# Will this change to a Trainium2 kernel pass its check?

The kernel runs 3 model parts in a row (tinyllama, hgrn, minicpm2) on the 8 cores of one Trainium2 chip. It is written with Tile and Bass and kept as a source tree under src/, which a build step joins into one file. The check builds it, runs it in the instruction-level simulator with the race detector on, and compares the outputs with a reference. The source before the change passes.

## The change

~~~diff
--- a/src/common/arena.py
+++ b/src/common/arena.py
@@ -27,17 +27,17 @@
     "t_down": (RD, [128, 6, 2048], BF16),
     "h_yuf": (RA, [128, 3, 12, 192], BF16),
     "h_o": (RA + 13824, [96, 2, 1536], BF16),
-    "h_gate": (H0, [128, 12, 512], BF16),
+    "h_gate": (RB, [128, 12, 512], BF16),
     "h_up": (Y0, [128, 12, 512], BF16),
     "h_down": (X0, [128, 4, 1536], BF16),
-    "m_kraw": (RB, [128, 24, 5, 64], BF16),
+    "m_kraw": (H0, [128, 24, 5, 64], BF16),
     "m_qkv": (RB + 15360, [128, 12, 320], BF16),
     "kT": (RC, [128, 12, 640], BF16),
     "m_o": (RC + 15360, [64, 3, 1536], BF16),
     "m_v": (RD, [128, 24, 5, 64], BF16),
     "m_gate": (RA, [128, 12, 480], BF16),
     "m_up": (RA + 11520, [128, 12, 480], BF16),
-    "m_down": (RB, [128, 4, 1536], BF16),
+    "m_down": (H0, [128, 4, 1536], BF16),
     "xt": (X0, [128, 3, 2048], BF16),
     "hT": (H0, [128, 16, 384], BF16),
     "junk": (Y0, [128, 2048], BF16),
@@ -129,9 +129,8 @@
 }
 _ALL = "rx txr ps ident ones onesf identf half eps parity vec diag rb sq txs stat ms rtok txp txw tg th tw tu hid hx zf tf keep zu trail zy ty ts raw2 h_yuf bias"
 USED = {
-    "first": f"{_ALL} xt t_kv t_qkv t_o t_gate t_up t_down h_o h_gate h_up h_down m_kraw m_v vraw g0 causal trig own junk ss rs hT qk turned v qkT rope nmx e esum rcp pT x1",
-    "second": f"{_ALL} rxa h_o h_gate h_up h_down m_kraw m_qkv m_v m_o m_gate m_up m_down kT own2 own2g x2 xs xr trig3 qblk pick x3 h3 sq3 r3 x4 diag24 rb24 qkv3 new3 rope3 knew vexp p3 top3 diag3 pT3 mixT tg3 th3 tw3 tu3 hid3 tx3",
-    "third": "rx ps ident x4 y2 rows2",
+    "first": f"{_ALL} xt t_kv t_qkv t_o t_gate t_up t_down h_o h_up h_down m_kraw vraw g0 causal trig own junk ss rs hT qk turned v qkT rope nmx e esum rcp pT x1",
+    "second": f"{_ALL} rxa h_o h_gate h_up h_down m_kraw m_qkv m_v m_o m_gate m_up m_down kT own2 own2g x2 xs xr trig3 qblk pick x3 h3 sq3 r3 x4 diag24 rb24 qkv3 new3 rope3 knew vexp p3 top3 diag3 pT3 mixT tg3 th3 tw3 tu3 hid3 tx3 y2 rows2",
 }
 def open_all(nc, base, psum):
     return SimpleNamespace(ps=psum, **{name: nc.alloc_sbuf_tensor_at(name, shape, dtype, offset=base + at) for name, (at, shape, dtype) in TABLE.items()})
--- a/src/hgrn/plan.py
+++ b/src/hgrn/plan.py
@@ -9,9 +9,10 @@
 def o(k):
     w = k.ins["hgrn_w_o"]
     stream.fetch(k, 7, [(k.m.h_o[:, i, 768 * h : 768 * h + 768], w[96 * i : 96 * i + 96, 768 * h : 768 * h + 768]) for i in range(2) for h in range(2)])
-def gate_up(k, *after):
+def up(k):
+    stream.fetch(k, 9, stream.quarters(k.m.h_up, k.ins["hgrn_w_mup"], 12))
+def gate(k, *after):
     stream.fetch(k, 8, stream.quarters(k.m.h_gate, k.ins["hgrn_w_mgate"], 12), *after)
-    stream.fetch(k, 9, stream.quarters(k.m.h_up, k.ins["hgrn_w_mup"], 12))
 def down(k, *after):
     w, t = k.ins["hgrn_w_mdown"], k.m.h_down
     stream.fetch(k, 10, [(t[:, :, c : c + 384], blocks(w[:, c : c + 384], 0, 4)) for c in range(0, 1536, 384)], *after)
--- a/src/schedule.py
+++ b/src/schedule.py
@@ -93,8 +93,9 @@
     t_plan.down(k, (s.kv, 34), exchange.arrived(k, 3))
     h_plan.gates(k, (s.fD, n.d))
     h_plan.o(k)
-    h_plan.gate_up(k)
+    h_plan.up(k)
     h_plan.down(k)
+    m_plan.keys(k)
     for c in range(2):
         steps = t_feed.hidden(k, c, n.u, 2 + c, lambda: n.at["rb", c])
         steps[2:2] = [root(k, n, c, 16, 8, 2048, c)]
@@ -103,7 +104,7 @@
             steps += [close.step(k, 0, 4, 32, lambda: n.at["summed"], n.at)]
         n.d = pipeline.run(n.d, steps)
         n.u += 6
-        gated = n.d
+        n.at["gated"] = n.d
         def y0(q, na):
             n.a = na
             if c and q == 1:
@@ -115,8 +116,6 @@
         exchange.scatter(k, 4 + c, m.txr[:, 0:3072].rearrange("p (s f) -> p s f", s=8), s.sentr[0])
         exchange.let_go(k, 2 + c)
     n.at["fed"] = n.a
-    m_plan.keys(k, (s.fD, gated))
-    m_plan.values(k, (s.fA, n.a), exchange.arrived(k, 5))
 def gate(k, n, c, extra):
     rx, arrived = exchange.view(k, 6 + c, 384), exchange.arrived(k, 6 + c)
     gates.gain(k, c, rx, arrived, n.at["fed"])
@@ -145,6 +144,10 @@
         exchange.let_go(k, 6 + c)
     def merged(c):
         return merge.mixed(k, c, 8 + c, 48, lambda: n.at["summed"], 2 + c)
+    h_plan.gate(k, (s.fD, n.at["gated"]), exchange.arrived(k, 7))
+    m_plan.values(k, (s.fA, n.at["fed"]))
+    m_plan.qkv(k)
+    m_plan.o(k)
     turn_keys(range(4))
     mix(0)
     turn_keys(range(4, 6))
@@ -153,30 +156,30 @@
     gate(k, n, 1, [merged(0)])
     turn_keys(range(6, 9))
     mix(1)
-    mixed = (s.fA, n.a), (s.eD, n.d)
     sums(k, n, 0, 96, 3, 5, 32)
+    m_plan.small(k)
+    m_plan.gate(k, (s.fA, n.a), (s.eD, n.d), exchange.arrived(k, 11))
     merge.prepare(k, 1)
     turn_keys(range(9, 12))
     turned = n.a
+    m_plan.up(k, exchange.arrived(k, 12))
+    m_plan.down(k, (s.eA, turned))
     warm.up(k, 4)
-    steps = h_feed.hidden(k, 0, n.u, 10, lambda: n.at["rb", 0])
-    steps[2:2] = [root(k, n, 0, 48, None, 1536, 4)]
-    steps[4:4] = [spread(k, n, 0, 4)]
     n.d = pipeline.run(n.d, [merged(1)])
     sums(k, n, 1, 96, 3, 6, 32)
     merge.residual(k, n.d)
-    n.d = pipeline.run(n.d, [*steps, root(k, n, 1, 48, None, 1536, 5), spread(k, n, 1, 5)])
-    n.u += 4
     enter.clear(k)
-    m_plan.small(k)
-    m_plan.qkv(k, exchange.arrived(k, 7))
-    m_plan.o(k)
-    m_plan.gate(k, *mixed, exchange.arrived(k, 11))
-    m_plan.up(k, exchange.arrived(k, 12))
-    m_plan.down(k)
+    steps = h_feed.hidden(k, 0, n.u, 10, lambda: n.at["rb", 0])
+    n.d = pipeline.run(n.d, [*steps[:2], root(k, n, 0, 48, None, 1536, 4), steps[2], spread(k, n, 0, 4), steps[3]])
+    root(k, n, 1, 48, None, 1536, 5)()
+    n.d = pipeline.run(n.d, steps[4:5], 0)
+    spread(k, n, 1, 5)()
+    n.d = pipeline.run(n.d, steps[5:6], 0)
     n.d = h_feed.last(k, n.d, 11, n.at["rb", 1])
     pool.wait_ge(s.eD, n.d)
     exchange.gather(k, 12, m.tx3[:, 0], s.sent3)
+    n.d = pipeline.run(n.d, steps[6:], 0)
+    n.u += 4
     minicpm2(k, n, y1d, turned)
 def minicpm2(k, n, y1d, turned):
     m, s, pool = k.m, k.s, k.nc.gpsimd
@@ -232,9 +235,9 @@
     exchange.gather(k, 14, m.tx3[:, 0], s.sent3)
     closed(0)
     closed(1)
-def third(k, n):
+    n.d = m_feed.close(k, n.d)
+def settle(k):
     s, pool = k.s, k.nc.gpsimd
-    n.d = m_feed.close(k, n.d)
     for sem, v in (
         *zip(s.arr, (80, 64, 64, 48, 16)),
         *zip(s.free, (64, 48, 48, 48)),
@@ -257,9 +260,8 @@
     store0()
     with section(k, "second", y1d):
         second(k, n, y1d)
+        settle(k)
         sp.wait_ge(s.root1, 56)
         sp.wait_ge(s.home, 64)
     store1()
-    with section(k, "third", []):
-        third(k, n)
 
~~~

## Review

The diff moves h_gate, m_kraw and m_down in the arena, drops the third section and reorders weight fetches. Which offsets do RA, RB, RC, RD, H0, Y0 and X0 have, and which table entries share their bytes?

~~~text
$ cat -n src/common/arena.py | sed -n '1,80p'
1	from types import SimpleNamespace
2	from concourse import mybir
3	F32, BF16 = mybir.dt.float32, mybir.dt.bfloat16
4	EPS = 1e-6
5	RA, RB, RC, RD = (24576 * i for i in range(4))
6	RAT, RBT, RDT = RA + 23040, RB + 23040, RD + 15360
7	RXS, RX = 4, 6144
8	RX0 = 4 * 24576
9	TXR = RX0 + RXS * RX
10	X0 = TXR + 9216
11	H0 = X0 + 12288
12	Y0 = H0 + 15360
13	W0 = Y0 + 12288
14	E0 = W0 + 16896
15	C0 = E0 + 8448
16	Z0 = C0 + 12928
17	BYTES = Z0 + 1280
18	HT, WT = H0 + 12288, W0 + 13824
19	TABLE = {
20	    "rx": (RX0, [128, RXS, 3072], BF16),
21	    "txr": (TXR, [128, 4608], BF16),
22	    "t_qkv": (RA, [128, 16, 384], BF16),
23	    "t_o": (RA + 12288, [128, 16, 256], BF16),
24	    "t_gate": (RB, [128, 16, 704], BF16),
25	    "t_up": (RC, [128, 16, 704], BF16),
26	    "t_kv": (RD, [128, 2, 16, 64], BF16),
27	    "t_down": (RD, [128, 6, 2048], BF16),
28	    "h_yuf": (RA, [128, 3, 12, 192], BF16),
29	    "h_o": (RA + 13824, [96, 2, 1536], BF16),
30	    "h_gate": (H0, [128, 12, 512], BF16),
31	    "h_up": (Y0, [128, 12, 512], BF16),
32	    "h_down": (X0, [128, 4, 1536], BF16),
33	    "m_kraw": (RB, [128, 24, 5, 64], BF16),
34	    "m_qkv": (RB + 15360, [128, 12, 320], BF16),
35	    "kT": (RC, [128, 12, 640], BF16),
36	    "m_o": (RC + 15360, [64, 3, 1536], BF16),
37	    "m_v": (RD, [128, 24, 5, 64], BF16),
38	    "m_gate": (RA, [128, 12, 480], BF16),
39	    "m_up": (RA + 11520, [128, 12, 480], BF16),
40	    "m_down": (RB, [128, 4, 1536], BF16),
41	    "xt": (X0, [128, 3, 2048], BF16),
42	    "hT": (H0, [128, 16, 384], BF16),
43	    "junk": (Y0, [128, 2048], BF16),
44	    "qk": (Y0, [128, 3, 5, 64], F32),
45	    "turned": (Y0 + 3840, [128, 3, 5, 64], BF16),
46	    "v": (Y0 + 5760, [128, 3, 64], BF16),
47	    "qkT": (Y0 + 6144, [128, 3, 384], BF16),
48	    "e": (Y0 + 8448, [128, 3, 384], BF16),
49	    "rope": (W0, [128, 2, 4, 160], F32),
50	    "own": (W0 + 5120, [96, 4, 256], BF16),
51	    "pT": (W0 + 7168, [128, 3, 384], BF16),
52	    "hid": (W0, [128, 6, 384], BF16),
53	    "tg": (W0 + 7680, [128, 2, 192], F32),
54	    "th": (W0 + 9216, [128, 2, 192], F32),
55	    "tw": (W0 + 10752, [128, 2, 192], F32),
56	    "tu": (W0 + 12288, [128, 2, 192], F32),
57	    "x1": (W0 + 13824, [128, 2, 384], F32),
58	    "rxa": (W0 + 3072, [128, 2304], BF16),
59	    "hx": (RDT, [128, 2, 12, 192], BF16),
60	    "zf": (W0, [96, 2, 192], F32),
61	    "tf": (W0 + 1536, [96, 2, 192], F32),
62	    "keep": (W0 + 3072, [96, 2, 192], F32),
63	    "zu": (W0 + 4608, [96, 2, 192], F32),
64	    "trail": (W0 + 6144, [96, 2, 2, 192], F32),
65	    "zy": (W0 + 9216, [96, 2, 192], F32),
66	    "ty": (W0 + 10752, [96, 2, 192], F32),
67	    "ts": (RAT, [96, 2, 2, 192], BF16),
68	    "raw2": (E0, [128, 2, 3, 96], BF16),
69	    "own2": (E0 + 1152, [128, 2, 3, 96], F32),
70	    "own2g": (E0 + 3456, [128, 2, 3, 96], F32),
71	    "x2": (E0 + 5760, [128, 2, 3, 96], F32),
72	    "xs": (E0 + 8064, [128, 3, 24], F32),
73	    "ident": (C0, [128, 128], BF16),
74	    "ones": (C0 + 256, [128, 128], BF16),
75	    "causal": (C0 + 512, [128, 128], BF16),
76	    "identf": (C0 + 768, [128, 128], F32),
77	    "onesf": (C0 + 1280, [128, 128], F32),
78	    "half": (C0 + 1792, [128, 1], F32),
79	    "eps": (C0 + 1824, [128, 1], F32),
80	    "parity": (C0 + 1856, [8, 2], F32),
~~~

The offsets are set in lines 5 to 17: m_kraw, 24*5*64*2 = 15360 bytes, moves from RB to H0, where hT lies, and fills H0 to Y0; h_gate, 12288 bytes, moves to RB, where t_gate lies. Which later entries are placed at H0, HT, RB or RBT?

~~~text
$ cat -n src/common/arena.py | sed -n '81,145p'
81	    "vraw": (C0 + 1888, [64, 128], BF16),
82	    "vec": (C0 + 2144, [128, 64], F32),
83	    "g0": (C0 + 2400, [128, 16], BF16),
84	    "trig": (C0 + 2432, [128, 2, 3, 32], BF16),
85	    "ss": (C0 + 2816, [128, 4], F32),
86	    "rs": (C0 + 2848, [128, 8], F32),
87	    "nmx": (C0 + 2880, [128, 12], F32),
88	    "esum": (C0 + 2944, [128, 12], F32),
89	    "rcp": (C0 + 3008, [128, 12], F32),
90	    "txp": (C0 + 3072, [128, 2, 384], BF16),
91	    "txw": (C0 + 4608, [96, 2, 512], BF16),
92	    "txs": (C0 + 6656, [1, 2, 192], F32),
93	    "stat": (C0 + 8192, [8, 2, 192], F32),
94	    "ms": (C0 + 9728, [96, 2, 2], F32),
95	    "rtok": (C0 + 9760, [96, 2, 2], F32),
96	    "bias": (C0 + 9792, [96, 2], F32),
97	    "rb": (C0 + 9824, [128, 2, 192], F32),
98	    "sq": (C0 + 11360, [128, 384], BF16),
99	    "diag": (C0 + 12128, [96, 2, 96], F32),
100	    "xr": (RDT, [128, 8, 72], F32),
101	    "x3": (RDT + 2304, [128, 288], BF16),
102	    "h3": (RDT + 2880, [128, 288], BF16),
103	    "x4": (RDT + 3456, [128, 288], F32),
104	    "qkv3": (RDT + 4608, [24, 5, 64], F32),
105	    "rows2": (RDT + 4608, [24, 1536], BF16),
106	    "new3": (RDT + 5888, [24, 5, 64], BF16),
107	    "rope3": (RDT + 6560, [24, 4, 128], F32),
108	    "qblk": (WT, [128, 940], BF16),
109	    "pT3": (WT + 1888, [128, 5, 72], BF16),
110	    "mixT": (WT + 2624, [64, 3, 24], BF16),
111	    "pick": (WT + 2784, [24, 72], BF16),
112	    "p3": (HT, [72, 641], BF16),
113	    "tg3": (HT + 1312, [128, 96], F32),
114	    "th3": (HT + 1696, [128, 96], F32),
115	    "tw3": (HT + 2080, [128, 96], F32),
116	    "tu3": (HT + 2464, [128, 96], F32),
117	    "hid3": (HT + 2848, [128, 4, 24], BF16),
118	    "tx3": (RBT, [128, 2, 288], BF16),
119	    "vexp": (RBT + 1152, [72, 128], BF16),
120	    "sq3": (Z0, [128, 288], BF16),
121	    "y2": (Z0, [128, 288], BF16),
122	    "diag3": (Z0 + 576, [72, 72], BF16),
123	    "knew": (Z0 + 736, [128, 12], BF16),
124	    "trig3": (Z0 + 768, [24, 2, 32], BF16),
125	    "top3": (Z0 + 896, [72, 8], F32),
126	    "r3": (Z0 + 928, [24, 4], F32),
127	    "diag24": (Z0 + 960, [24, 24], F32),
128	    "rb24": (Z0 + 1056, [128, 2, 24], F32),
129	}
130	_ALL = "rx txr ps ident ones onesf identf half eps parity vec diag rb sq txs stat ms rtok txp txw tg th tw tu hid hx zf tf keep zu trail zy ty ts raw2 h_yuf bias"
131	USED = {
132	    "first": f"{_ALL} xt t_kv t_qkv t_o t_gate t_up t_down h_o h_gate h_up h_down m_kraw m_v vraw g0 causal trig own junk ss rs hT qk turned v qkT rope nmx e esum rcp pT x1",
133	    "second": f"{_ALL} rxa h_o h_gate h_up h_down m_kraw m_qkv m_v m_o m_gate m_up m_down kT own2 own2g x2 xs xr trig3 qblk pick x3 h3 sq3 r3 x4 diag24 rb24 qkv3 new3 rope3 knew vexp p3 top3 diag3 pT3 mixT tg3 th3 tw3 tu3 hid3 tx3",
134	    "third": "rx ps ident x4 y2 rows2",
135	}
136	def open_all(nc, base, psum):
137	    return SimpleNamespace(ps=psum, **{name: nc.alloc_sbuf_tensor_at(name, shape, dtype, offset=base + at) for name, (at, shape, dtype) in TABLE.items()})
138	D, A, R = (0, 3, "fD", "eD"), (3, 3, "fA", "eA"), (6, 2, "fR", "eR")
139	def place(k, ring, t):
140	    return bank(k.m, ring[0] + t % ring[1])
141	def bank(m, i, dtype=F32):
142	    t = m.ps[:, i * 512 : (i + 1) * 512]
143	    return t if dtype == F32 else t.bitcast(dtype)
~~~

HT is H0 + 12288, so p3, tg3, th3, tw3, tu3 and hid3 now lie under m_kraw's last 3072 bytes. Which order does the schedule give the fetches and readers?

~~~text
$ cat -n src/schedule.py | sed -n '1,78p'
1	from types import SimpleNamespace
2	from src.common import consts, exchange, norm, pipeline, rows, warm
3	from src.common.arena import R
4	from src.common.section import section
5	from src.hgrn import feed as h_feed
6	from src.hgrn import gates, merge
7	from src.hgrn import mix as h_mix
8	from src.hgrn import plan as h_plan
9	from src.hgrn.config import TURNS
10	from src.minicpm2 import attend as m_attend
11	from src.minicpm2 import enter, keys
12	from src.minicpm2 import feed as m_feed
13	from src.minicpm2 import plan as m_plan
14	from src.minicpm2 import project as m_project
15	from src.tinyllama import attend, close, embed
16	from src.tinyllama import feed as t_feed
17	from src.tinyllama import mix as t_mix
18	from src.tinyllama import plan as t_plan
19	from src.tinyllama import project
20	ROWS0 = [192 * j + 96 * h for h in range(2) for j in range(2)]
21	ROWS1 = [96 * j for j in range(3)]
22	def sums(k, n, c, width, blocks, sqd, sent):
23	    n.a = n.at["summed"] = norm.sums(k, c, n.a, width, blocks, (k.s.sqd, sqd), sent)
24	def root(k, n, c, got, owners, d, r):
25	    def run():
26	        n.a = norm.root(k, c, n.a, got, owners, d, r)
27	    return run
28	def spread(k, n, c, r):
29	    def run():
30	        n.a = n.at["rb", c] = norm.spread(k, c, n.a, r)
31	    return run
32	def attention(k, n):
33	    m, s, pool = k.m, k.s, k.nc.gpsimd
34	    consts.matrices(k)
35	    t_plan.x(k)
36	    t_plan.qkv(k)
37	    t_plan.small(k)
38	    t_plan.o(k)
39	    t_plan.gate_up(k, 0)
40	    t_plan.gate_up(k, 1)
41	    t_plan.gate_up(k, 2, exchange.arrived(k, 1))
42	    consts.first(k)
43	    embed.pack(k)
44	    n.d = consts.vectors(k, embed.run(k, 0))
45	    seen, exped, turned = {}, {}, {}
46	    def step(u):
47	        if u < 12:
48	            n.a = exped[u] = attend.scores(k, u, n.a, seen[u // 4], turned.get(u - 3))
49	        if 1 <= u < 13:
50	            attend.weigh(k, u - 1, exped[u - 1])
51	        if 2 <= u < 14:
52	            on_d = u % 2 == 0
53	            attend.turn(k, u - 2, n.d if on_d else n.a)
54	            n.d, n.a = n.d + on_d, n.a + (not on_d)
55	            turned[u - 2] = (s.eD, n.d) if on_d else (s.eA, n.a)
56	        if u >= 3:
57	            free = (s.mixed, 2) if u >= 11 else (s.late, 2) if u >= 5 else None
58	            attend.mix(k, u - 3, turned[u - 3], free)
59	    warm.up(k, 7)
60	    for t in range(2):
61	        project.fill(k, t, t, 2 * t + 2)
62	    for t in range(2):
63	        project.drain(k, t, t)
64	        n.d = seen[t] = project.flip(k, t, n.d)
65	    n.a = 2
66	    project.fill_late(k, 2, 6, lambda b: step(b // 4) if b % 4 == 3 else None)
67	    for u in range(4, 15):
68	        step(u)
69	        if u == 4:
70	            project.scale_late(k, 2)
71	        if u == 5:
72	            project.turn(k, 2, (s.late, 2))
73	        if u == 6:
74	            n.d = seen[2] = project.flip(k, 2, n.d)
75	        if u == 10:
76	            attend.collect(k, 8, 0, 192, 0, 0)
77	            attend.collect(k, 8, 192, 256, 1, 0)
78	            pool.wait_ge(s.mixed, 1)
~~~

Which lines of the first and second section stand around the moved fetches of h_gate, m_kraw and m_v, and which semaphores guard them before the change?

~~~text
$ cat -n src/schedule.py | sed -n '79,158p'
79	            exchange.gather(k, 0, m.txp[:, 0], s.sent[0])
80	    attend.collect(k, 12, 256, 384, 1, 64)
81	    pool.wait_ge(s.mixed, 3)
82	    exchange.gather(k, 1, m.txp[:, 1], s.sent[1])
83	    warm.up(k, 8, (s.mixed, 3))
84	def tinyllama(k, n):
85	    m, s, pool = k.m, k.s, k.nc.gpsimd
86	    attention(k, n)
87	    for c in range(2):
88	        n.d = t_mix.run(k, c, n.d, exchange.view(k, c, 384), exchange.arrived(k, c), 16, n.at["summed"])
89	        pool.wait_ge(s.pay, 1 + c)
90	        exchange.gather(k, 2 + c, m.txp[:, c], s.sent[c])
91	        exchange.let_go(k, c)
92	        sums(k, n, c, 192, 2, 1 + c, 0)
93	    t_plan.down(k, (s.kv, 34), exchange.arrived(k, 3))
94	    h_plan.gates(k, (s.fD, n.d))
95	    h_plan.o(k)
96	    h_plan.gate_up(k)
97	    h_plan.down(k)
98	    for c in range(2):
99	        steps = t_feed.hidden(k, c, n.u, 2 + c, lambda: n.at["rb", c])
100	        steps[2:2] = [root(k, n, c, 16, 8, 2048, c)]
101	        steps[4:4] = [spread(k, n, c, c)]
102	        if c:
103	            steps += [close.step(k, 0, 4, 32, lambda: n.at["summed"], n.at)]
104	        n.d = pipeline.run(n.d, steps)
105	        n.u += 6
106	        gated = n.d
107	        def y0(q, na):
108	            n.a = na
109	            if c and q == 1:
110	                sums(k, n, 0, 192, 2, 3, 16)
111	            return n.a
112	        n.d, n.a = t_feed.down(k, c, n.d, n.a, n.u, 16 * c, y0)
113	        pool.wait_ge(s.eD, n.d)
114	        pool.wait_ge(s.eA, n.a)
115	        exchange.scatter(k, 4 + c, m.txr[:, 0:3072].rearrange("p (s f) -> p s f", s=8), s.sentr[0])
116	        exchange.let_go(k, 2 + c)
117	    n.at["fed"] = n.a
118	    m_plan.keys(k, (s.fD, gated))
119	    m_plan.values(k, (s.fA, n.a), exchange.arrived(k, 5))
120	def gate(k, n, c, extra):
121	    rx, arrived = exchange.view(k, 6 + c, 384), exchange.arrived(k, 6 + c)
122	    gates.gain(k, c, rx, arrived, n.at["fed"])
123	    h_plan.own(k, c, rx, arrived)
124	    steps = gates.steps(k, c, lambda: n.at["rb", c])
125	    steps[1:1] = [root(k, n, c, 32, 6, 1536, 2 + c)]
126	    steps[3:3] = [spread(k, n, c, 2 + c)]
127	    n.d = pipeline.run(n.d, [*steps, *extra])
128	def first(k, n, y0d):
129	    tinyllama(k, n)
130	    gates.biases(k)
131	    row = [rows.step(k, c, 512, ROWS0, lambda c=c: (k.s.eD, n.at["y", c]), 0, y0d[c], k.s.root0) for c in range(2)]
132	    gate(k, n, 0, [row[0], close.step(k, 1, 5, 32, lambda: n.at["summed"], n.at), row[1]])
133	    sums(k, n, 1, 192, 2, 4, 16)
134	def second(k, n, y1d):
135	    m, s, pool = k.m, k.s, k.nc.gpsimd
136	    def turn_keys(pairs):
137	        for j in pairs:
138	            n.a = keys.pair(k, j, n.a)
139	    def mix(c):
140	        n.d, n.a = h_mix.run(k, c, n.d, n.a, (s.sentr[0], 32))
141	        pool.wait_ge(s.eD, n.d)
142	        pool.wait_ge(s.eA, n.a)
143	        pool.wait_ge(s.raw[c], 16)
144	        exchange.scatter(k, 8 + c, m.txr[:, 2304 * c : 2304 * c + 2304].rearrange("p (s f) -> p s f", s=8), s.sentr[c])
145	        exchange.let_go(k, 6 + c)
146	    def merged(c):
147	        return merge.mixed(k, c, 8 + c, 48, lambda: n.at["summed"], 2 + c)
148	    turn_keys(range(4))
149	    mix(0)
150	    turn_keys(range(4, 6))
151	    merge.prepare(k, 0)
152	    warm.up(k, 6)
153	    gate(k, n, 1, [merged(0)])
154	    turn_keys(range(6, 9))
155	    mix(1)
156	    mixed = (s.fA, n.a), (s.eD, n.d)
157	    sums(k, n, 0, 96, 3, 5, 32)
158	    merge.prepare(k, 1)
~~~

Lines 96 to 119 fetched h_gate, h_up and h_down without explicit wait, and keys and values waited for fD at gated and fA at n.a. In the h plan, o, gate, up and down go through stream.fetch with slot numbers 7 to 10. Which engine issues a fetch, and how do its waits and its loaded count work?

~~~text
$ cat -n src/common/stream.py | sed -n '1,30p'
1	DMAS = (0, 4, 4, 4, 4, 8, 4, 4, 4, 4, 4, 4, 4, 4, 4, 4, 4, 4)
2	def fetch(k, n, parts, *after, later=0):
3	    sp = k.nc.sync
4	    assert len(parts) == DMAS[n]
5	    for i, (out, in_) in enumerate(parts):
6	        for w in after if i == later else ():
7	            sp.wait_ge(*w)
8	        sp.dma_start(out=out, in_=in_).then_inc(k.s.ld[n], 16)
9	def loaded(k, n):
10	    return k.s.ld[n], 16 * DMAS[n]
11	def blocks(w, first, count, p=128):
12	    return w[first : first + count * p, :].rearrange("(k p) n -> p k n", p=p)
13	def quarters(tile, w, nb):
14	    n = nb // 4
15	    return [(tile[:, n * i : n * i + n], blocks(w, 128 * n * i, n)) for i in range(4)]
16	def halves(tile, w, nb):
17	    n = nb // 2
18	    return [(tile[:, n * i : n * i + n], blocks(w, 128 * n * i, n)) for i in range(2)]
~~~

h_gate is read by h_feed.hidden and h_feed.last, and m_kraw must be gone from H0 before hid3 and others are written. Which lines of the hgrn feed name HT tiles, and which ring and semaphores does hidden use?

~~~text
$ cat -n src/hgrn/feed.py | sed -n '1,40p'
1	from src.common import exchange, ffn, stream
2	from src.common.arena import D
3	from src.hgrn.config import NB, STEPS, TURNS, block, unit_place
4	def hidden(k, c, u, piece, rb, ring=D):
5	    m, s = k.m, k.s
6	    rx = exchange.view(k, piece, 288)
7	    pairs = [(*[lambda b, t=t, j=j: t[:, b, 128 * j : 128 * j + 128] for t in (m.h_gate, m.h_up)], 128, None) for j in range(STEPS)]
8	    hid = lambda j: m.hid[:, j, 192 * c : 192 * c + 192]
9	    ready = [exchange.arrived(k, piece), stream.loaded(k, 8), stream.loaded(k, 9)]
10	    return ffn.hidden(k, u, pairs, lambda b: block(rx, b), NB, (m.rb[:, c], lambda: (s.eA, rb())), hid, ready, ring)
11	def down(k, c, na, u, sent, turns=TURNS):
12	    m, s = k.m, k.s
13	    hid = lambda i: m.hid[:, i, 192 * c : 192 * c + 192]
14	    weights = lambda i, b: m.h_down[:, i, 128 * b : 128 * b + 128]
15	    parts = m.txr[:, 2304 * c : 2304 * c + 2304]
16	    return ffn.down(k, 0, na, turns, STEPS, hid, weights, lambda p: unit_place(parts, p), [(s.hid, u), stream.loaded(k, 10)], (s.sentr[c], sent), both=False)[1]
17	def last(k, nd, piece, rb):
18	    m, s = k.m, k.s
19	    rx = exchange.view(k, piece, 288)
20	    x = lambda b: rx[:, 2 * (b // 3) + 1, 96 * (b % 3) + 72 : 96 * (b % 3) + 96]
21	    gate, up = (lambda b, j, t=t: t[:, b, 128 * j : 128 * j + 128] for t in (m.h_gate, m.h_up))
22	    nd = ffn.thin(k, nd, 0, NB, x, gate, up, (m.rb[:, 1, 168:192], (s.eA, rb)), [exchange.arrived(k, piece), stream.loaded(k, 8), stream.loaded(k, 9)])
23	    weights = lambda i, b: m.h_down[:, i, 128 * b : 128 * b + 128]
24	    return ffn.thin_sums(k, nd, STEPS, lambda i: m.hid3[:, i, :], weights, m.tx3[:, 0], [(s.tn, 3), stream.loaded(k, 10)])
~~~

The fetch of m_down at H0 waits for eA at turned, the last key turn. What reads m_kraw in keys.pair, which semaphore marks the end of that read, and which PSUM ring does it use?

~~~text
$ cat -n src/minicpm2/keys.py | sed -n '1,40p'
1	from concourse import mybir
2	from src.common import stream
3	from src.common.arena import BF16, bank
4	from src.minicpm2.config import BLK
5	ACTF = mybir.ActivationFunctionType
6	def pair(k, j, na):
7	    nc, m, s = k.nc, k.m, k.s
8	    pt = bank(m, 3 + na % 3, BF16)[:, 0:640]
9	    nc.tensor.wait_ge(*stream.loaded(k, 11))
10	    nc.tensor.wait_ge(s.eA, na - 2)
11	    for i in range(BLK):
12	        for half in range(2):
13	            op = nc.tensor.transpose(pt[64 * half : 64 * half + 64, 128 * i : 128 * i + 128], m.m_kraw[:, 2 * j + half, i, :], m.ident[:])
14	    op.then_inc(s.fA, 1)
15	    nc.scalar.wait_ge(s.fA, na + 1)
16	    nc.scalar.activation(out=m.kT[:, j, :], in_=pt, func=ACTF.Copy).then_inc(s.eA, 1)
17	    return na + 1
~~~

keys.pair reads m_kraw on the tensor engine and ends with eA, so eA at turned covers m_down. The counts of the split pipeline are an open hazard. The split of the run puts last between steps[5] and steps[6:] of hidden. How does ffn.hidden use the count given, the temporaries and the semaphores, and does any pair depend on the step positions?

~~~text
$ cat -n src/common/ffn.py | sed -n '1,80p'
1	from concourse import mybir
2	from src.common.arena import D, bank, place
3	ALU, ACTF = mybir.AluOpType, mybir.ActivationFunctionType
4	def _gate(k, u, n, tok, hid):
5	    nc, m, s, w = k.nc, k.m, k.s, u % 2
6	    nc.vector.wait_ge(s.th, u + 1)
7	    nc.vector.scalar_tensor_tensor(out=m.tw[0:n, w, 0:tok], in0=m.th[0:n, w, 0:tok], scalar=1.0, in1=m.tg[0:n, w, 0:tok], op0=ALU.add, op1=ALU.mult).then_inc(s.tw, 1)
8	    nc.vector.wait_ge(s.tw, u + 1)
9	    nc.vector.scalar_tensor_tensor(out=hid, in0=m.tw[0:n, w, 0:tok], scalar=0.5, in1=m.tu[0:n, w, 0:tok], op0=ALU.mult, op1=ALU.mult).then_inc(s.hid, 1)
10	def hidden(k, u0, pairs, x, nb, rb, hid, ready, ring=D):
11	    nc, m, s = k.nc, k.m, k.s
12	    tok, banks, f, e = rb[0].shape[1], ring[1], getattr(s, ring[2]), getattr(s, ring[3])
13	    def step(q):
14	        (*weights, n, loaded), (j, i) = pairs[q // 2], divmod(q, 2)
15	        u, w = u0 + j, (u0 + j) % 2
16	        def fill(t):
17	            for wait in ready if q == 0 else ():
18	                nc.tensor.wait_ge(*wait)
19	            if i == 0 and loaded:
20	                nc.tensor.wait_ge(*loaded)
21	            if t >= banks:
22	                nc.tensor.wait_ge(e, t - banks + 1)
23	            for b in range(nb):
24	                op = nc.tensor.matmul(place(k, ring, t)[0:n, 0:tok], weights[i](b), x(b), start=b == 0, stop=b == nb - 1)
25	            op.then_inc(f, 1)
26	        def drain(t):
27	            nc.vector.wait_ge(f, t + 1)
28	            if q == 0:
29	                nc.vector.wait_ge(*rb[1]())
30	            if i and u >= 2:
31	                nc.vector.wait_ge(s.hid, u - 1)
32	            nc.vector.tensor_tensor(out=(m.tg, m.tu)[i][0:n, w, 0:tok], in0=place(k, ring, t)[0:n, 0:tok], in1=rb[0][0:n], op=ALU.mult).then_inc(e, 1)
33	            if i == 0:
34	                nc.scalar.wait_ge(e, t + 1)
35	                if u >= 2:
36	                    nc.scalar.wait_ge(s.tw, u - 1)
37	                nc.scalar.activation(out=m.th[0:n, w, 0:tok], in_=m.tg[0:n, w, 0:tok], func=ACTF.Tanh, scale=0.5).then_inc(s.th, 1)
38	            elif j:
39	                _gate(k, u - 1, pairs[j - 1][2], tok, hid(j - 1))
40	            if q == 2 * len(pairs) - 1:
41	                nc.vector.wait_ge(e, t + 1)
42	                _gate(k, u, n, tok, hid(j))
43	        return fill, drain
44	    return [step(q) for q in range(2 * len(pairs))]
45	def down(k, nd, na, pairs, steps, hid, weights, out, ready, sent, between=lambda q, na: na, both=True):
46	    nc, m, s = k.nc, k.m, k.s
47	    for w in ready:
48	        nc.tensor.wait_ge(*w)
49	    for q, pair in enumerate(pairs):
50	        on_d = both and q % 2 == 0
51	        t = nd if on_d else na
52	        nd, na = nd + on_d, na + (not on_d)
53	        ps = bank(m, t % 3 + (0 if on_d else 3))[:, 0:384].rearrange("p (j t) -> p j t", j=2)
54	        nc.tensor.wait_ge(s.eD if on_d else s.eA, t - 2)
55	        for j, block in enumerate(pair):
56	            for i in range(steps):
57	                op = nc.tensor.matmul(ps[:, j, :], weights(i, block), hid(i), start=i == 0, stop=i == steps - 1, skip_group_check=True)
58	        op.then_inc(s.fD if on_d else s.fA, 1)
59	        to = out(pair)
60	        if len(to.shape) == 4:
61	            ps = ps.rearrange("p j (h t) -> p j h t", h=2)
62	        if on_d:
63	            nc.vector.wait_ge(s.fD, t + 1)
64	            if q == 0:
65	                nc.vector.wait_ge(*sent)
66	            nc.vector.tensor_copy(out=to, in_=ps).then_inc(s.eD, 1)
67	        else:
68	            nc.scalar.wait_ge(s.fA, t + 1)
69	            if q <= 1:
70	                nc.scalar.wait_ge(*sent)
71	            nc.scalar.activation(out=to, in_=ps, func=ACTF.Copy).then_inc(s.eA, 1)
72	        na = between(q, na)
73	    return nd, na
74	def thin(k, nd, r, nb, x, gate, up, rb, ready):
75	    nc, m, s = k.nc, k.m, k.s
76	    ps = bank(m, nd % 3)[:, 0:192].rearrange("p (i m t) -> p i m t", i=2, m=4)
77	    nc.tensor.wait_ge(s.eD, nd - 2)
78	    for w in ready:
79	        nc.tensor.wait_ge(*w)
80	    for i, weights in enumerate((gate, up)):
~~~

The same split calls pipeline.run with a third argument of 0. What does that argument mean, and in which order does run place fills and drains and count the D ring?

~~~text
$ cat -n src/common/pipeline.py | sed -n '1,40p'
1	LAG = 3
2	def run(nd, steps, lag=LAG):
3	    behind = []
4	    for step in steps:
5	        if callable(step):
6	            step()
7	            continue
8	        fill, drain = step
9	        fill(nd)
10	        behind.append((drain, nd))
11	        nd += 1
12	        if len(behind) > lag:
13	            drain, t = behind.pop(0)
14	            drain(t)
15	    for drain, t in behind:
16	        drain(t)
17	    return nd
~~~

root and spread for column 1 move between steps. Which semaphores and tiles do norm.sums, norm.root and norm.spread use, and which counts do they expect from other increments?

~~~text
$ cat -n src/common/norm.py | sed -n '1,80p'
1	from concourse import mybir
2	from src.common import exchange
3	from src.common.arena import bank
4	ALU, ACTF = mybir.AluOpType, mybir.ActivationFunctionType
5	def sums(k, c, na, n, blocks, ready, sent):
6	    nc, m, s = k.nc, k.m, k.s
7	    ps = bank(m, 3 + na % 3)[0:1, 0:n]
8	    nc.tensor.wait_ge(*ready)
9	    nc.tensor.wait_ge(s.eA, na - 2)
10	    for i in range(blocks):
11	        op = nc.tensor.matmul(ps, m.ones[:, 0:1], m.sq[:, i * n : (i + 1) * n], start=i == 0, stop=i == blocks - 1)
12	    op.then_inc(s.fA, 1)
13	    nc.scalar.wait_ge(s.fA, na + 1)
14	    nc.scalar.wait_ge(s.sents[c], sent)
15	    nc.scalar.activation(out=m.txs[:, c, 0:n], in_=ps, func=ACTF.Copy).then_inc(s.eA, 1)
16	    nc.gpsimd.wait_ge(s.eA, na + 1)
17	    exchange.share(k, c, n)
18	    return na + 1
19	def root(k, c, na, got, owners, d, r):
20	    nc, m, s = k.nc, k.m, k.s
21	    ps = bank(m, 3 + na % 3)[0:96, 0:2]
22	    nc.tensor.wait_ge(s.stat[c], got)
23	    nc.tensor.wait_ge(s.eA, na - 2)
24	    if owners:
25	        for h in range(2):
26	            op = nc.tensor.matmul(ps[:, h : h + 1], m.stat[0:owners, c, 96 * h : 96 * h + 96], m.onesf[0:owners, 0:1], start=h == 0, stop=h == 1, skip_group_check=True)
27	    else:
28	        op = nc.tensor.matmul(ps, m.stat[:, c, 0:96], m.parity[:], start=True, stop=True)
29	    op.then_inc(s.fA, 1)
30	    nc.scalar.wait_ge(s.fA, na + 1)
31	    nc.scalar.activation(out=m.ms[:, c], in_=ps, func=ACTF.Identity, scale=1.0 / d, bias=m.eps[0:96]).then_inc(s.eA, 1)
32	    nc.gpsimd.wait_ge(s.eA, na + 1)
33	    nc.gpsimd.tensor_tensor(out=m.rtok[:, c], in0=m.ms[:, c], in1=m.half[0:96].to_broadcast([96, 2]), op=ALU.pow).then_inc(s.powd, 1)
34	    nc.vector.wait_ge(s.powd, r + 1)
35	    for h in range(2):
36	        op = nc.vector.tensor_scalar(out=m.diag[:, h, :], in0=m.identf[0:96, 0:96], scalar1=m.rtok[:, c, h : h + 1], scalar2=None, op0=ALU.mult)
37	    op.then_inc(s.dgd, 1)
38	    return na + 1
39	def spread(k, c, na, r):
40	    nc, m, s = k.nc, k.m, k.s
41	    ps = bank(m, 3 + na % 3)[:, 0:192]
42	    nc.tensor.wait_ge(s.dgd, r + 1)
43	    nc.tensor.wait_ge(s.eA, na - 2)
44	    for h in range(2):
45	        op = nc.tensor.matmul(ps[:, 96 * h : 96 * h + 96], m.onesf[0:96, :], m.diag[:, h, :], start=h == 0, stop=h == 1, skip_group_check=True)
46	    op.then_inc(s.fA, 1)
47	    nc.scalar.wait_ge(s.fA, na + 1)
48	    nc.scalar.activation(out=m.rb[:, c], in_=ps, func=ACTF.Copy).then_inc(s.eA, 1)
49	    return na + 1
~~~

m_kraw moves to H0, where hT lies. Which lines of src name hT, rows2 or third?

~~~text
$ grep -rnE 'm\.hT|rows2|third|s\.fin|\bfin\b|tile_critical|store1|store0|schedule' src
src/main.py:3:from src import schedule
src/main.py:19:        schedule.run(k, y0d, y1d, lambda: store.rows0(k, outs[0], y0d), lambda: store.rows1(k, outs[1], y1d))
src/main.py:20:        nc.sync.dma_start(out=outs[2][:, :], in_=k.m.rows2[:])
src/minicpm2/feed.py:35:        v.tensor_copy(out=m.rows2[:, 128 * first : 128 * (first + n)], in_=pt).then_inc(s.eD, 1)
src/schedule.py:235:def third(k, n):
src/schedule.py:249:def run(k, y0d, y1d, store0, store1):
src/schedule.py:257:    store0()
src/schedule.py:262:    store1()
src/schedule.py:263:    with section(k, "third", []):
src/schedule.py:264:        third(k, n)
src/common/section.py:6:    with k.tc.tile_critical(name=name, done=done):
src/common/section.py:9:        for engine, sem in zip(engines, k.s.fin):
src/common/arena.py:105:    "rows2": (RDT + 4608, [24, 1536], BF16),
src/common/arena.py:134:    "third": "rx ps ident x4 y2 rows2",
src/common/sems.py:20:    s.fin = [tc.alloc_semaphore(f"fin{i}") for i in range(5)]
src/tinyllama/project.py:37:    return k.nc.tensor.matmul(ps[:, 0:384], m.hT[:, b, t * 128 : t * 128 + 128], m.t_qkv[:, b, :], start=b == 0, stop=b == NB - 1, skip_group_check=True)
src/tinyllama/embed.py:31:            out = m.hT[:, 8 * half : 8 * half + 8, t * 128 : t * 128 + 128]
~~~

hT is named as an output at embed.py line 31 and read at project.py line 37 by PE. Which semaphores and engines do thin and thin_sums use, and can last sit between steps 5 and 6 of hidden without a count of eD or tn being met early?

~~~text
$ cat -n src/common/ffn.py | sed -n '74,130p'
74	def thin(k, nd, r, nb, x, gate, up, rb, ready):
75	    nc, m, s = k.nc, k.m, k.s
76	    ps = bank(m, nd % 3)[:, 0:192].rearrange("p (i m t) -> p i m t", i=2, m=4)
77	    nc.tensor.wait_ge(s.eD, nd - 2)
78	    for w in ready:
79	        nc.tensor.wait_ge(*w)
80	    for i, weights in enumerate((gate, up)):
81	        for j in range(4):
82	            for b in range(nb):
83	                op = nc.tensor.matmul(ps[:, i, j, :], weights(b, j), x(b), start=b == 0, stop=b == nb - 1, skip_group_check=True)
84	    op.then_inc(s.fD, 1)
85	    v4 = lambda t: t[:].rearrange("p (m t) -> p m t", m=4)
86	    scale = rb[0].unsqueeze(1).to_broadcast([128, 4, 24])
87	    nc.vector.wait_ge(*rb[1])
88	    nc.vector.wait_ge(s.fD, nd + 1)
89	    nc.vector.tensor_tensor(out=v4(m.tg3), in0=ps[:, 0], in1=scale, op=ALU.mult).then_inc(s.tn, 1)
90	    nc.scalar.wait_ge(s.tn, 3 * r + 1)
91	    nc.scalar.activation(out=m.th3[:], in_=m.tg3[:], func=ACTF.Tanh, scale=0.5).then_inc(s.ta, 1)
92	    nc.vector.tensor_tensor(out=v4(m.tu3), in0=ps[:, 1], in1=scale, op=ALU.mult).then_inc(s.eD, 1)
93	    nc.vector.wait_ge(s.ta, r + 1)
94	    nc.vector.scalar_tensor_tensor(out=m.tw3[:], in0=m.th3[:], scalar=1.0, in1=m.tg3[:], op0=ALU.add, op1=ALU.mult).then_inc(s.tn, 1)
95	    nc.vector.wait_ge(s.tn, 3 * r + 2)
96	    nc.vector.wait_ge(s.eD, nd + 1)
97	    nc.vector.scalar_tensor_tensor(out=m.hid3[:].rearrange("p m t -> p (m t)"), in0=m.tw3[:], scalar=0.5, in1=m.tu3[:], op0=ALU.mult, op1=ALU.mult).then_inc(s.tn, 1)
98	    return nd + 1
99	def thin_sums(k, nd, steps, hid, weights, tx, ready, sent=None):
100	    nc, m, s = k.nc, k.m, k.s
101	    ps = bank(m, nd % 3)[:, 0:288]
102	    nc.tensor.wait_ge(s.eD, nd - 2)
103	    for w in ready:
104	        nc.tensor.wait_ge(*w)
105	    for b in range(12):
106	        for i in range(steps):
107	            op = nc.tensor.matmul(ps[:, 24 * b : 24 * b + 24], weights(i, b), hid(i), start=i == 0, stop=i == steps - 1, skip_group_check=True)
108	    op.then_inc(s.fD, 1)
109	    nc.vector.wait_ge(s.fD, nd + 1)
110	    if sent:
111	        nc.vector.wait_ge(*sent)
112	    nc.vector.tensor_copy(out=tx, in_=ps).then_inc(s.eD, 1)
113	    return nd + 1
~~~

The bytes of HT hold p3, tg3, th3, tw3, tu3 and hid3; thin writes there after fD (ffn.py 88).

## Verdict

1. m_kraw moves to H0, h_gate to RB and m_down to H0; keys loses its waits, values loses arrived(5), hidden is split around last, and third joins second.
2. m_kraw replaces hT, which PE reads (project.py 37). SP waits fD n.d at schedule.py 94 first, and PE order covers hT. The risk that weighs most is its last 3072 bytes under p3 and tg3 to hid3 (HT). thin writes there after fD (ffn.py 88), which follows the key turns on PE.
3. h_gate, m_qkv and m_o replace t_gate and t_up: fD at gated precedes them on SP. m_v: fA at fed plus arrived(7). m_gate: fA and eD after mix(1). m_down: eA at turned, after the m_kraw reads (keys.py 13-16); it ends at HT.
4. The split keeps eD, hid and tw in order on DVE. root(1) rewrites the shared diag after drain 0 has waited for rb 0 (ffn.py 29), hence after spread(0). last uses tiles (tg3 to hid3) and tn that the hgrn hidden steps do not use.

Forecast: passes.

## The check

~~~text
tile_stack_tinyllama_hgrn_minicpm2.py: 37 modules, 1643 lines
Relative error of output 0 in the simulator: 4.099e-03
Relative error of output 1 in the simulator: 5.728e-03
Relative error of output 2 in the simulator: 5.608e-03
1 passed
~~~

## What the pass rests on

The changed kernel passed, as forecast, with errors up to 5.728e-03. m_down's move out of RB keeps h_gate's bytes until hidden's last fills. Where does the library raise RaceCondition and the potentially conflicting message?

~~~text
$ grep -rnE 'RaceCondition|potentially conflicting' lib/concourse
(library or docs, not printed)
~~~

Which lines of schedule.py now name m_plan.down, m_plan.up, the hidden steps and the rest fills that read h_gate after piece 12 is sent?

~~~text
$ grep -rnE 'm_plan\.|steps\[|rest\[|fill\(|gather\(k, 1[234]|enter\.run' src/schedule.py
61:        project.fill(k, t, t, 2 * t + 2)
98:    m_plan.keys(k)
101:        steps[2:2] = [root(k, n, c, 16, 8, 2048, c)]
102:        steps[4:4] = [spread(k, n, c, c)]
124:    steps[1:1] = [root(k, n, c, 32, 6, 1536, 2 + c)]
125:    steps[3:3] = [spread(k, n, c, 2 + c)]
148:    m_plan.values(k, (s.fA, n.at["fed"]))
149:    m_plan.qkv(k)
150:    m_plan.o(k)
160:    m_plan.small(k)
161:    m_plan.gate(k, (s.fA, n.a), (s.eD, n.d), exchange.arrived(k, 11))
165:    m_plan.up(k, exchange.arrived(k, 12))
166:    m_plan.down(k, (s.eA, turned))
173:    n.d = pipeline.run(n.d, [*steps[:2], root(k, n, 0, 48, None, 1536, 4), steps[2], spread(k, n, 0, 4), steps[3]])
175:    n.d = pipeline.run(n.d, steps[4:5], 0)
177:    n.d = pipeline.run(n.d, steps[5:6], 0)
180:    exchange.gather(k, 12, m.tx3[:, 0], s.sent3)
181:    n.d = pipeline.run(n.d, steps[6:], 0)
197:    def fill(*turns):
199:            rest[t][0](t)
202:            rest[t][1](t)
205:    n.d, n.a = enter.run(k, n.d, n.a, 0, lambda: fill(0))
208:    fill(1, 2)
214:    fill(3, 4)
219:    fill(5)
223:    exchange.gather(k, 13, m.tx3[:, 1], s.sent4)
225:    fill(6, 7)
231:    n.d, n.a = enter.run(k, n.d, n.a, 1, lambda: None, rest_of_down)
235:    exchange.gather(k, 14, m.tx3[:, 0], s.sent3)
~~~

schedule.py 166 fetches m_down after arrived 12, while fills at 181, 205, 208, 214 and 225 still read h_gate. Does placing m_down back at RB bring a failure?

The choice of H0 for m_down keeps the bytes of h_gate, now at RB, free of later fetches. SP fetches m_down (schedule.py 166) once arrived 12 and eA at turned are met, but no wait holds it behind the last h_gate reads on the tensor engine, in steps[6:] (line 181) and the rest fills (205 to 225). With m_down at RB again, both tiles cover the same 12288 bytes, so the DMA writes over a gate weight still in use: an unordered write beside reads, and later fills that find foreign bytes.

~~~diff
--- a/src/common/arena.py
+++ b/src/common/arena.py
@@ -37,7 +37,7 @@
     "m_v": (RD, [128, 24, 5, 64], BF16),
     "m_gate": (RA, [128, 12, 480], BF16),
     "m_up": (RA + 11520, [128, 12, 480], BF16),
-    "m_down": (H0, [128, 4, 1536], BF16),
+    "m_down": (RB, [128, 4, 1536], BF16),
     "xt": (X0, [128, 3, 2048], BF16),
     "hT": (H0, [128, 16, 384], BF16),
     "junk": (Y0, [128, 2048], BF16),
~~~

The build should accept it; the run should stop with RaceCondition between the m_down DMA on SP and a matmul on the tensor engine that reads h_gate, or, less likely, with the conflicting-bytes read check on h_gate.

~~~text
tile_stack_tinyllama_hgrn_minicpm2.py: 37 modules, 1643 lines
E   concourse.bass_interp.WorkerRaceCondition: Worker process crashed during simulation: 1 (exit code 1), 2 (exit code 1), 3 (exit code 1), 4 (exit code 1), 5 (exit code 1), 6 (exit code 1)
E   Worker 1 raised bass_rust.RaceCondition: Single-core race (core 0)
E   WRITE(timed_kernel/m_down_118) without proper synchronization with prior op READ(timed_kernel/h_gate_108) which is PE instruction #1539, but this WRITE is only synchronized with PE instructions through #1458. The current op is SDMA packets on HWDGE queue of SP (qSPDynamicHW) engines 0,1,2,3,4,5,6,7,8,9,10,11,12,13,14,15 (#86 on engine 0).
E   Prior Instruction I-3788 :  PE Matmult wait:S[ld9]>=64 out=[dt.float32@banks_set+3072:[[4096, 128], [1, 192]]] in=[dt.bfloat16@timed_kernel/rx_98_set+9216:[[12288, 128], [288, 2], [1, 96]], dt.bfloat16@timed_kernel/h_gate_108_set:[[6144, 128], [1, 128]]] start_tensor_calc=True stop_tensor_calc=False tile_size=(128, 128) tile_position=(0, 0)  layer=timed_kernel
E   Current Instruction I-3298 :  SP DMACopy wait:S[eA]>=59 out=[dt.bfloat16@timed_kernel/m_down_118_set:[[6144, 128], [1536, 3], [1, 768]]] in=[dt.bfloat16@minicpm2_w_down_set:[[1536, 128], [196608, 3], [1, 768]]] queue=qSPDynamicHW mode=Copy oob_is_err=True cce_op=AluOpType.bypass single_packet=False ant_dge_precooked=True  update:S[ld17]+=16 layer=timed_kernel
E   Prior READ AP: PhysicalAccessPattern(ap=[[6144, 128], [1, 128]], offset=0, dtype=dt.bfloat16, dynamic_ap_info=None, memref='timed_kernel/h_gate_108', memsetref='timed_kernel/h_gate_108_set', shape_register=None, bass_ap=None)
E   Current WRITE AP: PhysicalAccessPattern(ap=[[6144, 128], [1536, 3], [1, 768]], offset=0, dtype=dt.bfloat16, dynamic_ap_info=None, memref='timed_kernel/m_down_118', memsetref='timed_kernel/m_down_118_set', shape_register=None, bass_ap=None)
E   Shadow view of prior READ:569
E   Shadow view of current WRITE:1789
E   Prior Instruction Traceback:
E     File "test_sim_stack_tinyllama_hgrn_minicpm2.py", line 1161, in test_tile_stack_tinyllama_hgrn_minicpm2
E       _rtest()
E     File "test_sim_stack_tinyllama_hgrn_minicpm2.py", line 867, in test_tile_stack_tinyllama_hgrn_minicpm2
E       _ret = tile_stack_tinyllama_hgrn_minicpm2_kernel(tc, ins, outs)
E     File "src/main.py:19, in tile_stack_tinyllama_hgrn_minicpm2_kernel
E       schedule__run(k, y0d, y1d, lambda: common_store__rows0(k, outs[0], y0d), lambda: common_store__rows1(k, outs[1], y1d))
E     File "src/schedule.py:262, in schedule__run
E       schedule__second(k, n, y1d)
E     File "src/schedule.py:183, in schedule__second
E       schedule__minicpm2(k, n, y1d, turned)
E     File "src/schedule.py:205, in schedule__minicpm2
E       n.d, n.a = minicpm2_enter__run(k, n.d, n.a, 0, lambda: fill(0))
E     File "src/minicpm2/enter.py:16, in minicpm2_enter__run
E       behind_sum()
E     File "src/schedule.py:205, in <lambda>
E       n.d, n.a = minicpm2_enter__run(k, n.d, n.a, 0, lambda: fill(0))
E     File "src/schedule.py:199, in fill
E       rest[t][0](t)
E     File "src/common/ffn.py:24, in fill
E       op = nc.tensor.matmul(common_arena__place(k, ring, t)[0:n, 0:tok], weights[i](b), x(b), start=b == 0, stop=b == nb - 1)
E   Current Instruction Traceback:
E     File "test_sim_stack_tinyllama_hgrn_minicpm2.py", line 1161, in test_tile_stack_tinyllama_hgrn_minicpm2
E       _rtest()
E     File "test_sim_stack_tinyllama_hgrn_minicpm2.py", line 867, in test_tile_stack_tinyllama_hgrn_minicpm2
E       _ret = tile_stack_tinyllama_hgrn_minicpm2_kernel(tc, ins, outs)
E     File "src/main.py:19, in tile_stack_tinyllama_hgrn_minicpm2_kernel
E       schedule__run(k, y0d, y1d, lambda: common_store__rows0(k, outs[0], y0d), lambda: common_store__rows1(k, outs[1], y1d))
E     File "src/schedule.py:262, in schedule__run
E       schedule__second(k, n, y1d)
E     File "src/schedule.py:166, in schedule__second
...
E     File "src/common/stream.py:8, in common_stream__fetch
E       sp.dma_start(out=out, in_=in_).then_inc(k.s.ld[n], 16)
E   caused by RuntimeError: in instruction I-3298: OpDebugInfo(OpDebugInfoData { op_name: None, tensorizer_id: None, filename: Some("tile_stack_tinyllama_hgrn_minicpm2.py"), lineno: Some(496), bass_funcname: Some("common_stream__fetch"), kernel_name: Some("test_tile_stack_tinyllama_hgrn_minicpm2:timed_kernel"), 
E   (The other workers' errors are in this exception's `raised`, and on stderr.)
1 failed
~~~

## Why

In src/common/arena.py the change places h_gate at RB and m_down at H0, so the m_down fetch on the SP queue does not write over h_gate. That fetch (schedule.py 166) waits for eA at turned and follows m_up's wait for arrived 12. With m_down alone put back at RB, the run stopped with RaceCondition, which bears this out: the m_down write was synchronized with PE only through instruction #1458, while #1539, a matmul of fill(0) at schedule.py 205, reads h_gate. The runs do not isolate the m_kraw move, the dropped waits of keys and values, the split of hidden or the merge of the third section.

In these runs m_down and h_gate on separate bytes held, and both at RB failed, with the m_down fetch not ordered after a later h_gate read.

Read before the verdict: src/common/arena.py:1-80, src/common/arena.py:81-145, src/schedule.py:1-78, src/schedule.py:79-158, src/common/stream.py:1-30, src/hgrn/feed.py:1-40, src/minicpm2/keys.py:1-40, src/common/ffn.py:1-80, src/common/pipeline.py:1-40, src/common/norm.py:1-80, src/common/ffn.py:74-130.
